# Will this change to a Trainium2 kernel pass its check?

The kernel runs 3 model parts in a row (beit, qwen317, starcoder3) on the 8 cores of one Trainium2 chip. It is written with Tile and Bass and kept as a source tree under src/, which a build step joins into one file. The check builds it, runs it in the instruction-level simulator with the race detector on, and compares the outputs with a reference. The source before the change passes.

## The change

~~~diff
--- a/src/beit/attn.py
+++ b/src/beit/attn.py
@@ -71,11 +71,13 @@
     mm.then_inc(s["a_o"], 1)
 def dve(k):
     nc, s = k.nc.vector, k.sem
-    for u in range(-2, UNITS):
-        if u + 2 < UNITS:
-            n = u + 2
+    def largest(n):
+        if n < UNITS:
             nc.wait_ge(s["a_s"], n + 1)
             nc.tensor_reduce(k.sb("b_nmax")[:, n : n + 1], banks(k, n)[:, 0:640], axis=FREE, op=MAX, negate=True).then_inc(s["a_max"], 1)
+    for u in range(-2, UNITS):
+        if u < 5:
+            largest(u + 2)
         if u >= 0:
             nc.wait_ge(s["a_exp"], u + 1)
             nc.reciprocal(k.sb("b_rec")[:, u : u + 1], k.sb("b_sum")[:, u : u + 1]).then_inc(s["a_rec"], 1)
@@ -87,6 +89,8 @@
                     nc.wait_ge(s["a_o"], TURN[u - 2] + 1)
                 n = MIXT.stop if u in TURN else MIXT.start
                 nc.tensor_copy(k.sb("b_pT")[:, u % 2, 0:n], k.bank_bf(6)[:, 0:n]).then_inc(s["a_pd"], 1)
+            if u >= 5:
+                largest(u + 2)
             if u - 1 in TURN:
                 out_dve(k, TURN[u - 1])
 def last_turn_dve(k, a):
@@ -123,8 +127,8 @@
                           scale=k.sb("b_rec")[:, n : n + 1]).then_inc(s["a_mix"], 1)
         if u - 2 in TURN:
             out_act(k, TURN[u - 2])
-def pool(k, slots):
-    for a in slots:
+def pool(k):
+    for a in range(TILES):
         k.nc.gpsimd.wait_ge(k.sem["a_od"], a + 1)
         k.nc.gpsimd.wait_ge(k.sem["a_oa"], a + 1)
         if a == EARLY:
--- a/src/beit/load.py
+++ b/src/beit/load.py
@@ -2,7 +2,7 @@
 from src.beit.config import EARLY, ORDER, SLOT, TILES
 from src.common.consts import VECS, column
 from src.common.kit import ADD, MUL
-WQKV, BV, TOEP, WUP, FILL, WDOWN, END = 2, 8, 9, 10, 11, 16, 17
+WQKV, BV, TOEP, WUP, FILL, WDOWN, END = 2, 8, 9, 10, 11, 15, 16
 X = (0, 1, 5, 6, 7)
 SEMS = ("b_pre", "b_ga", "b_own")
 OWN = 8 * 16
--- a/src/qwen/load.py
+++ b/src/qwen/load.py
@@ -2,9 +2,9 @@
 from src.common.kit import MUL
 WQ = FILL
 WKV = WQ + 1
-GATE_UP = (WKV + 2, WKV + 3, BEIT_END, BEIT_END + 2)
-WO = BEIT_END + 1
-WDOWN = BEIT_END + 3
+GATE_UP = (WKV + 2, BEIT_END, BEIT_END + 1, BEIT_END + 3)
+WO = BEIT_END + 2
+WDOWN = BEIT_END + 4
 END = WDOWN + 6
 SEMS = ("q_small_in", "q_gain")
 def projection(k, name, lo, n, credits):
@@ -13,12 +13,12 @@
     at = slice(half * 8, half * 8 + 8)
     return k.sb("q_wgu")[:, at, n, :], rows(k, f"qwen317_w_{('gate', 'up')[n]}")[:, at, :], credits
 def first_loads(k):
-    out = [projection(k, "q", 0, 256, None), projection(k, "k", 256, 128, None), projection(k, "v", 384, 128, None), gate_up(k, 0, 0, None), gate_up(k, 0, 1, None)]
+    out = [projection(k, "q", 0, 256, None), projection(k, "k", 256, 128, None), projection(k, "v", 384, 128, None), gate_up(k, 0, 0, None)]
     assert len(out) == BEIT_WDOWN - FILL
     return out
 def loads(k):
     summed, handed, mixed = (("a_in1", 48),), (("y_in0", 16), ("h_sent", 32)), (("o_in0", 16),)
-    out = [gate_up(k, 1, 0, summed), (k.sb("q_wo")[:], rows(k, "qwen317_w_o"), summed), gate_up(k, 1, 1, handed)]
+    out = [gate_up(k, 0, 1, summed), gate_up(k, 1, 0, summed), (k.sb("q_wo")[:], rows(k, "qwen317_w_o"), summed), gate_up(k, 1, 1, handed)]
     down = rows(k, "qwen317_w_down")
     out += [(k.sb("q_wdown")[:, m, :], down[:, m, :], handed if m < 3 else mixed) for m in range(6)]
     assert len(out) == END - BEIT_END
--- a/src/sections/first.py
+++ b/src/sections/first.py
@@ -19,10 +19,10 @@
     b_ln1.pe(k)
     b_attn.pe(k)
     b_attn.last_turn_pe(k, 3)
-    b_oproj.sum_pe(k, 0)
     b_attn.out_pe(k, 3)
     b_attn.last_turn_pe(k, 4)
     b_attn.out_pe(k, 4)
+    b_oproj.sum_pe(k, 0)
     b_oproj.turn_pe(k, 0)
     b_oproj.residual_pe(k, 0)
     consts.pe(k, 2)
@@ -65,9 +65,9 @@
     k.table(TABLE)
     b_attn.act(k)
     b_attn.out_act(k, 3)
+    b_attn.out_act(k, 4)
     b_oproj.root_act(k, 0)
     b_oproj.norm_act(k, 0)
-    b_attn.out_act(k, 4)
     b_oproj.root_act(k, 1)
     b_oproj.norm_act(k, 1)
     b_mlp.up_act(k, 0)
@@ -100,11 +100,11 @@
     b_ln1.dve(k)
     b_attn.dve(k)
     b_attn.last_turn_dve(k, 3)
-    b_oproj.add_dve(k, 0)
     b_attn.last_turn_dve(k, 4)
     b_attn.out_dve(k, 3)
+    b_attn.out_dve(k, 4)
+    b_oproj.add_dve(k, 0)
     b_oproj.norm_dve(k, 0)
-    b_attn.out_dve(k, 4)
     b_oproj.gain_dve(k, 0)
     b_oproj.residual_dve(k, 0)
     q_load.gains_dve(k)
@@ -147,9 +147,8 @@
     consts.pool(k)
     b_fold.scale_pool(k)
     b_oproj.residual_pool(k)
-    b_attn.pool(k, (0, 1, 2, 3))
+    b_attn.pool(k)
     b_oproj.pool(k, 0)
-    b_attn.pool(k, (4,))
     b_oproj.pool(k, 1)
     q_load.tables_pool(k)
     b_mlp.down_pool(k, 0)
~~~

## Review

The change moves the order of the DVE maxima, the joining of out stages 3 and 4, one weight slot count in beit/load.py and the order of qwen loads. This read asks how src/beit/attn.py sets the waits and banks of each stage.

~~~text
$ cat -n src/beit/attn.py | sed -n '1,80p'
1	from src.beit import load
2	from src.beit.config import EARLY, ORDER, TILES
3	from src.common import clock, consts, exchange, stream
4	from src.common.kit import ACT, FREE, MAX
5	UNITS, AHEAD = 2 * TILES, 3
6	SEMS = ("a_s", "a_max", "a_exp", "a_rec", "a_pt", "a_pd", "a_pa", "a_av", "a_mix", "a_t", "a_td", "a_o", "a_od", "a_oa", "a_sent")
7	REMOTE = ("a_in0", "a_in1")
8	SCORES = (0, 2, 4, 0, 2, 4, 0, 4, 0, 4)
9	OUT = (2, 2, 0, 4, 0)
10	ISSUE = {0: (3,), 1: (4,), 2: (5,), 3: (6,), 5: (7,), 6: (8,), 7: (9,)}
11	TURN = {4: 0, 6: 1, 8: 2}
12	MIXT = slice(640, 768)
13	def emptied(s, u):
14	    return (s["a_pa"], (u + 1) // 4) if u % 4 == 3 else (s["a_pd"], u + 1 - (u + 1) // 4)
15	def pe(k):
16	    nc, s, p, pT, v = k.nc.tensor, k.sem, k.sb("b_p"), k.sb("b_pT"), k.sb("b_v")
17	    clock.spin(k, 3, 3)
18	    nc.wait_ge(s["l_z"], 2)
19	    nc.wait_ge(s["l_qe"], 3 * TILES)
20	    nc.wait_ge(s["l_ve"], TILES)
21	    nc.wait_ge(s["c_d"], consts.VECS[1])
22	    stream.landed(k, nc, load.TOEP)
23	    for u in range(AHEAD):
24	        scores(k, u)
25	    for u in range(UNITS):
26	        nc.wait_ge(s["a_exp"], u + 1)
27	        if u:
28	            nc.wait_ge(*emptied(s, u - 1))
29	        for c in range(TILES):
30	            tr = nc.transpose(k.bank_bf(6)[:, c * 128 : (c + 1) * 128], p[:, u % AHEAD, c * 128 : (c + 1) * 128], k.sb("ident")[:])
31	        if u in TURN:
32	            nc.wait_ge(s["a_mix"], 2 * TURN[u] + 2)
33	            tr = nc.transpose(k.bank_bf(6)[:, MIXT], k.sb("b_mix")[:, TURN[u], :], k.sb("ident")[:])
34	        tr.then_inc(s["a_pt"], 1)
35	        for n in ISSUE.get(u, ()):
36	            scores(k, n)
37	        nc.wait_ge(*emptied(s, u))
38	        if u:
39	            nc.wait_ge(s["a_mix"], u)
40	        head = u % 2 * 64
41	        for c in range(TILES):
42	            mm = nc.matmul(k.bank(7)[:, 0:64], pT[:, u % 2, c * 128 : (c + 1) * 128], v[:, c, head : head + 64], start=c == 0, stop=c == TILES - 1)
43	        mm.then_inc(s["a_av"], 1)
44	        if u in TURN:
45	            out_pe(k, TURN[u])
46	def scores(k, u):
47	    nc, i, head = k.nc.tensor, ORDER[u // 2], u % 2
48	    ps, u0 = banks(k, u), 512 - 128 * i
49	    for lo, hi in ((0, 512), (512, 640)):
50	        nc.matmul(ps[:, lo:hi], k.sb("flip")[:], k.sb("b_toep")[:, head, u0 + lo : u0 + hi], start=True, stop=False)
51	        mm = nc.matmul(ps[:, lo:hi], k.sb("b_qT")[:, head, i * 128 : (i + 1) * 128], k.sb("b_kT")[:, lo:hi], start=False, stop=True)
52	    mm.then_inc(k.sem["a_s"], 1)
53	def banks(k, u):
54	    return k.bank(SCORES[u], 2)
55	def last_turn_pe(k, a):
56	    nc, s = k.nc.tensor, k.sem
57	    nc.wait_ge(s["a_mix"], 2 * a + 2)
58	    nc.wait_ge(s["a_td"], a - 3)
59	    nc.transpose(k.bank_bf(6)[:, MIXT], k.sb("b_mix")[:, a, :], k.sb("ident")[:]).then_inc(s["a_t"], 1)
60	def out_pe(k, a):
61	    nc, s = k.nc.tensor, k.sem
62	    if a == 0:
63	        nc.wait_ge(s["b_wol"], 1)
64	    if a >= 3:
65	        nc.wait_ge(s["a_td"], a - 2)
66	    if a in (1, 4):
67	        nc.wait_ge(s["a_od"], 1 if a == 1 else 3)
68	        nc.wait_ge(s["a_oa"], 1 if a == 1 else 3)
69	    for n in range(2):
70	        mm = nc.matmul(k.bank(OUT[a] + n), k.sb("b_pT")[:, int(a == 4), MIXT], k.sb("b_wol")[:, n * 512 : (n + 1) * 512], start=True, stop=True)
71	    mm.then_inc(s["a_o"], 1)
72	def dve(k):
73	    nc, s = k.nc.vector, k.sem
74	    for u in range(-2, UNITS):
75	        if u + 2 < UNITS:
76	            n = u + 2
77	            nc.wait_ge(s["a_s"], n + 1)
78	            nc.tensor_reduce(k.sb("b_nmax")[:, n : n + 1], banks(k, n)[:, 0:640], axis=FREE, op=MAX, negate=True).then_inc(s["a_max"], 1)
79	        if u >= 0:
80	            nc.wait_ge(s["a_exp"], u + 1)
~~~

The printed lines show SCORES at line 8, ISSUE at line 10, bank pair OUT at line 9, and waits of out_pe at lines 63 to 68. This read asks what dve, last_turn_dve, the act half and pool wait on and write.

~~~text
$ cat -n src/beit/attn.py | sed -n '72,150p'
72	def dve(k):
73	    nc, s = k.nc.vector, k.sem
74	    for u in range(-2, UNITS):
75	        if u + 2 < UNITS:
76	            n = u + 2
77	            nc.wait_ge(s["a_s"], n + 1)
78	            nc.tensor_reduce(k.sb("b_nmax")[:, n : n + 1], banks(k, n)[:, 0:640], axis=FREE, op=MAX, negate=True).then_inc(s["a_max"], 1)
79	        if u >= 0:
80	            nc.wait_ge(s["a_exp"], u + 1)
81	            nc.reciprocal(k.sb("b_rec")[:, u : u + 1], k.sb("b_sum")[:, u : u + 1]).then_inc(s["a_rec"], 1)
82	            if u % 4 != 3:
83	                nc.wait_ge(s["a_pt"], u + 1)
84	                if u >= 2:
85	                    nc.wait_ge(s["a_av"], u - 1)
86	                if u - 2 in TURN:
87	                    nc.wait_ge(s["a_o"], TURN[u - 2] + 1)
88	                n = MIXT.stop if u in TURN else MIXT.start
89	                nc.tensor_copy(k.sb("b_pT")[:, u % 2, 0:n], k.bank_bf(6)[:, 0:n]).then_inc(s["a_pd"], 1)
90	            if u - 1 in TURN:
91	                out_dve(k, TURN[u - 1])
92	def last_turn_dve(k, a):
93	    nc, s = k.nc.vector, k.sem
94	    nc.wait_ge(s["a_t"], a - 2)
95	    if a == 3:
96	        nc.wait_ge(s["a_o"], 3)
97	    nc.tensor_copy(k.sb("b_pT")[:, int(a == 4), MIXT], k.bank_bf(6)[:, MIXT]).then_inc(s["a_td"], 1)
98	def out_dve(k, a):
99	    k.nc.vector.wait_ge(k.sem["a_o"], a + 1)
100	    k.nc.vector.tensor_copy(k.sb("b_opart")[:, a, 0:512], k.bank(OUT[a])).then_inc(k.sem["a_od"], 1)
101	def out_act(k, a):
102	    k.nc.scalar.wait_ge(k.sem["a_o"], a + 1)
103	    k.nc.scalar.activation(k.sb("b_opart")[:, a, 512:1024], k.bank(OUT[a] + 1), ACT.Copy).then_inc(k.sem["a_oa"], 1)
104	def act(k):
105	    nc, s = k.nc.scalar, k.sem
106	    for u in range(UNITS + 2):
107	        if u < UNITS:
108	            nc.wait_ge(s["a_max"], u + 1)
109	            if u >= AHEAD:
110	                nc.wait_ge(s["a_pt"], u - AHEAD + 1)
111	            nc.activation(k.sb("b_p")[:, u % AHEAD, :], banks(k, u)[:, 0:640], ACT.Exp, bias=k.sb("b_nmax")[:, u : u + 1],
112	                          accum_out=k.sb("b_sum")[:, u : u + 1]).then_inc(s["a_exp"], 1)
113	        if 1 <= u <= UNITS and u % 4 == 0:
114	            n = u - 1
115	            nc.wait_ge(s["a_pt"], n + 1)
116	            nc.wait_ge(s["a_av"], n - 1)
117	            nc.activation(k.sb("b_pT")[:, 1, 0:640], k.bank_bf(6)[:, 0:640], ACT.Copy).then_inc(s["a_pa"], 1)
118	        if u >= 2:
119	            n = u - 2
120	            nc.wait_ge(s["a_av"], n + 1)
121	            nc.wait_ge(s["a_rec"], n + 1)
122	            nc.activation(k.sb("b_mix")[:, n // 2, n % 2 * 64 : n % 2 * 64 + 64], k.bank(7)[:, 0:64], ACT.Copy,
123	                          scale=k.sb("b_rec")[:, n : n + 1]).then_inc(s["a_mix"], 1)
124	        if u - 2 in TURN:
125	            out_act(k, TURN[u - 2])
126	def pool(k, slots):
127	    for a in slots:
128	        k.nc.gpsimd.wait_ge(k.sem["a_od"], a + 1)
129	        k.nc.gpsimd.wait_ge(k.sem["a_oa"], a + 1)
130	        if a == EARLY:
131	            k.nc.gpsimd.wait_ge(k.sem["a_in0"], EARLY * exchange.LANDED)
132	        g = int(a >= EARLY)
133	        exchange.scatter(k, k.sb(f"b_orecv{g}")[:, a - g * EARLY, :], k.sb("b_opart")[:, a, :], "R (S q) f -> S (R q) f", f"a_in{g}", "a_sent")
~~~

The maxima and out stages are one half of the change. This read asks in which order PE and ACT of src/sections/first.py run their stages before the change.

~~~text
$ cat -n src/sections/first.py | sed -n '1,80p'
1	from src.beit import attn as b_attn
2	from src.beit import fold as b_fold
3	from src.beit import ln1 as b_ln1
4	from src.beit import load as b_load
5	from src.beit import mlp as b_mlp
6	from src.beit import oproj as b_oproj
7	from src.beit import tail as b_tail
8	from src.common import clock, consts, stream
9	from src.common.counts import TABLE
10	from src.qwen import attn as q_attn
11	from src.qwen import load as q_load
12	from src.qwen import oproj as q_oproj
13	from src.qwen import qkv as q_qkv
14	def pe(k):
15	    k.nc.tensor.wait_ge(k.sem["c_pool"], 4)
16	    clock.spin(k, 3, 6)
17	    consts.pe(k, 0)
18	    clock.spin(k, 2, 3)
19	    b_ln1.pe(k)
20	    b_attn.pe(k)
21	    b_attn.last_turn_pe(k, 3)
22	    b_oproj.sum_pe(k, 0)
23	    b_attn.out_pe(k, 3)
24	    b_attn.last_turn_pe(k, 4)
25	    b_attn.out_pe(k, 4)
26	    b_oproj.turn_pe(k, 0)
27	    b_oproj.residual_pe(k, 0)
28	    consts.pe(k, 2)
29	    q_load.gains_pe(k)
30	    b_oproj.sum_pe(k, 1)
31	    b_mlp.up_pe(k, 0)
32	    b_oproj.turn_pe(k, 1)
33	    b_oproj.residual_pe(k, 1)
34	    b_mlp.down_pe(k, 0)
35	    b_mlp.down_pe(k, 1)
36	    b_mlp.up_pe(k, 1, {1: lambda: b_tail.reduce_pe(k, 0), 2: lambda: b_tail.square_pe(k, 0), 3: lambda: b_tail.reduce_pe(k, 1)})
37	    b_tail.square_pe(k, 1)
38	    b_mlp.down_pe(k, 2)
39	    q_qkv.pe(k, 0, 0, 16)
40	    q_qkv.pe(k, 1, 0, 4)
41	    q_attn.turn_pe(k, 0)
42	    q_qkv.pe(k, 1, 4, 6)
43	    q_attn.scores_pe(k, 0)
44	    q_qkv.pe(k, 1, 6, 14)
45	    q_attn.weights_pe(k, 0)
46	    q_qkv.pe(k, 1, 14, 15)
47	    q_attn.mix_pe(k, 0)
48	    q_qkv.pe(k, 1, 15, 16)
49	    q_oproj.pe(k, 0)
50	    b_mlp.down_pe(k, 3)
51	    q_attn.turn_pe(k, 1)
52	    q_attn.scores_pe(k, 1)
53	    q_oproj.sum_pe(k, 0)
54	    b_mlp.down_pe(k, 4, (0,))
55	    q_oproj.square_pe(k, 0)
56	    b_mlp.down_pe(k, 4, (1,))
57	    q_attn.weights_pe(k, 1)
58	    q_attn.mix_pe(k, 1)
59	    q_oproj.pe(k, 1)
60	def act(k):
61	    b_load.gains(k, k.nc.scalar)
62	    consts.loads(k, k.nc.scalar, 0)
63	    consts.loads(k, k.nc.scalar, 1, 0, 3)
64	    b_ln1.act(k)
65	    k.table(TABLE)
66	    b_attn.act(k)
67	    b_attn.out_act(k, 3)
68	    b_oproj.root_act(k, 0)
69	    b_oproj.norm_act(k, 0)
70	    b_attn.out_act(k, 4)
71	    b_oproj.root_act(k, 1)
72	    b_oproj.norm_act(k, 1)
73	    b_mlp.up_act(k, 0)
74	    b_mlp.down_act(k, 0)
75	    b_mlp.down_act(k, 1)
76	    b_mlp.up_act(k, 1, 0, 2)
77	    b_tail.square_act(k, 0)
78	    b_mlp.up_act(k, 1, 2, 3)
79	    b_tail.square_out(k, 0)
80	    b_mlp.up_act(k, 1, 3, 4)
~~~

The printed part of first.py shows sum_pe(0) at line 22 ahead of out_pe(3), and root_act(0) ahead of out_act(4). The largest(7) and largest(8) calls move behind the DVE pT copies of units 5 and 6, and largest(9) behind the reciprocal of unit 7, whose pT copy is on ACT; scores for them are issued at lines 35 to 36 before the emptied wait of line 37, so no block shows. Open: do banks of b_oproj collide with OUT, and do its waits order the new sequence?

~~~text
$ cat -n src/beit/oproj.py | sed -n '1,80p'
1	from src.beit import load
2	from src.beit.config import FT, GROUPS
3	from src.common import exchange, rows
4	from src.common.consts import column
5	from src.common.counts import ROOT_LN2, STAT_LN2
6	from src.common.kit import ACT, ADD, MUL, SUB
7	SEMS = ("o_p", "o_d", "o_a", "o_xb", "b_wol", "h_sent")
8	PE, DVE = 4, 9
9	REMOTE = ("h_in0", "h_in1")
10	SUMS, RESIDUAL = (2, 4), (2, 6)
11	HALF = 512
12	def count(g):
13	    return 16 * (GROUPS[g][1] - GROUPS[g][0])
14	def residual_pool(k):
15	    nc, s = k.nc.gpsimd, k.sem
16	    nc.wait_ge(s["b_own"], load.OWN)
17	    nc.tensor_tensor(k.sb("b_wol")[:], k.sb("b_wo")[:], k.sb("b_lsa")[:], MUL).then_inc(s["b_wol"], 1)
18	    n = count(1)
19	    nc.tensor_tensor(k.sb("b_xb1")[:], k.sb("b_bo")[:], k.sb("b_lsa")[0:n], MUL).then_inc(s["o_xb"], 1)
20	    for g in (0, 1):
21	        nc.wait_ge(s["o_xb"], g + 1)
22	        nc.tensor_tensor(k.sb(f"b_xb{g}")[:], k.sb("b_xb1")[0 : count(g)], k.sb(f"b_xown{g}")[:], ADD).then_inc(s["o_xb"], 1)
23	def sum_pe(k, g):
24	    nc, s, (lo, hi), n = k.nc.tensor, k.sem, GROUPS[g], count(g)
25	    nc.wait_ge(s[f"a_in{g}"], (hi - lo) * exchange.LANDED)
26	    nc.wait_ge(s["a_od"], 4 if g else 2)
27	    nc.wait_ge(s["a_oa"], 4 if g else 2)
28	    for h in range(2):
29	        for a in range(hi - lo):
30	            mm = nc.matmul(k.bank(SUMS[g] + h)[0:n, :], k.sb("pickw")[:, 64 - 16 * a : 64 - 16 * a + n], k.sb(f"b_orecv{g}")[:, a, h * HALF : (h + 1) * HALF], start=a == 0, stop=a == hi - lo - 1)
31	        mm.then_inc(s["o_p"], 1)
32	def turn_pe(k, g):
33	    nc, s, n = k.nc.tensor, k.sem, count(g)
34	    nc.wait_ge(s["a_mix"], 10)
35	    nc.wait_ge(s["o_d"], DVE * g + 6)
36	    nc.wait_ge(s["o_a"], g + 1)
37	    for j in range(FT):
38	        t = nc.transpose(k.bank_bf(7)[:, j * n : (j + 1) * n], k.sb(f"b_h2{g}")[:, j * 128 : (j + 1) * 128], k.sb("ident")[0:n, 0:n])
39	    t.then_inc(s["o_p"], 1)
40	def residual_pe(k, g):
41	    nc, s, n = k.nc.tensor, k.sem, count(g)
42	    for j in range(FT):
43	        t = nc.transpose(k.bank(RESIDUAL[g])[:, j * n : (j + 1) * n], k.sb(f"b_x1{g}")[:, j * 128 : (j + 1) * 128], k.sb("ident32")[0:n, 0:n])
44	    t.then_inc(s["o_p"], 1)
45	def small(k, g):
46	    n = count(g)
47	    return k.sb("b_bn")[0:n, g], k.sb("b_mv")[0:n, g], k.sb("b_rs")[0:n, 2 * g : 2 * g + 2]
48	def add_dve(k, g):
49	    nc, s, x1, n = k.nc.vector, k.sem, k.sb(f"b_x1{g}"), count(g)
50	    bn, mv, _ = small(k, g)
51	    nc.wait_ge(s["o_xb"], 2 + g)
52	    for h in range(2):
53	        at = slice(h * HALF, (h + 1) * HALF)
54	        nc.wait_ge(s["o_p"], PE * g + h + 1)
55	        nc.tensor_tensor(x1[:, at], k.bank(SUMS[g] + h)[0:n, :], k.sb(f"b_xb{g}")[:, at], ADD).then_inc(s["o_d"], 1)
56	        nc.wait_ge(s["o_d"], DVE * g + 2 * h + 1)
57	        nc.bn_stats(out=bn[:, h, :], in_=x1[:, at]).then_inc(s["o_d"], 1)
58	    nc.wait_ge(s["o_d"], DVE * g + 4)
59	    nc.bn_aggr(out=mv, in_=bn).then_inc(s["stat"], 1)
60	def root_act(k, g):
61	    nc, s = k.nc.scalar, k.sem
62	    _, mv, rs = small(k, g)
63	    nc.wait_ge(s["stat"], STAT_LN2 + g + 1)
64	    rows.inverse_root(k, rs[:, 0:1], mv[:, 1:2], ROOT_LN2 + g, k.sb("eps6")[0 : count(g)])
65	def norm_dve(k, g):
66	    nc, s, x1 = k.nc.vector, k.sem, k.sb(f"b_x1{g}")
67	    _, mv, rs = small(k, g)
68	    nc.wait_ge(s["root"], ROOT_LN2 + g + 1)
69	    nc.scalar_tensor_tensor(rs[:, 1:2], mv[:, 0:1], -1.0, rs[:, 0:1], MUL, MUL).then_inc(s["o_d"], 1)
70	    nc.tensor_scalar(k.sb(f"b_h2{g}")[:, 0:HALF], x1[:, 0:HALF], mv[:, 0:1], rs[:, 0:1], SUB, MUL).then_inc(s["o_d"], 1)
71	def norm_act(k, g):
72	    nc, s = k.nc.scalar, k.sem
73	    _, _, rs = small(k, g)
74	    nc.wait_ge(s["o_d"], DVE * g + 5)
75	    nc.activation(k.sb(f"b_h2{g}")[:, HALF:], k.sb(f"b_x1{g}")[:, HALF:], ACT.Identity, bias=rs[:, 1:2], scale=rs[:, 0:1]).then_inc(s["o_a"], 1)
76	def gain_dve(k, g):
77	    nc, s, n = k.nc.vector, k.sem, count(g)
78	    nc.wait_ge(s["o_p"], PE * g + 3)
79	    turned = k.bank_bf(7)[:, 0 : FT * n].rearrange("p (j t) -> p j t", t=n)
80	    gain, bias = (column(k, f"beit_{name}_m", 0, FT).unsqueeze(2).to_broadcast([128, FT, n]) for name in ("g", "b"))
~~~

The banks of b_oproj are 2 and 3 for sum 0, 4 and 5 for sum 1, RESIDUAL 2 and 6, and 7 in turn_pe, and sum_pe(0) at lines 25 to 27 waits for a_in0 and two a_od and a_oa. The diff also moves gate_up(0, 1) past the BEIT loads, and load indexes change meaning. This grep asks where src uses stream and the load indexes GATE_UP, BEIT_END, BEIT_WDOWN and WKV.

~~~text
$ grep -rnE 'stream\.|GATE_UP|BEIT_END|BEIT_WDOWN|load\.WDOWN|load\.END|load\.WO|load\.FILL|WKV' src
src/qwen/mlp.py:9:    down, down_load, part, recv = "q_wdown", load.WDOWN, "q_part", "q_recv"
src/qwen/mlp.py:14:        for n in load.GATE_UP:
src/qwen/mlp.py:15:            stream.landed(k, nc, n)
src/qwen/load.py:1:from src.beit.load import END as BEIT_END, FILL, WDOWN as BEIT_WDOWN, rows
src/qwen/load.py:4:WKV = WQ + 1
src/qwen/load.py:5:GATE_UP = (WKV + 2, WKV + 3, BEIT_END, BEIT_END + 2)
src/qwen/load.py:6:WO = BEIT_END + 1
src/qwen/load.py:7:WDOWN = BEIT_END + 3
src/qwen/load.py:17:    assert len(out) == BEIT_WDOWN - FILL
src/qwen/load.py:24:    assert len(out) == END - BEIT_END
src/qwen/qkv.py:19:            for n in (load.WQ, load.WKV, load.WKV + 1):
src/qwen/qkv.py:20:                stream.landed(k, nc, n)
src/qwen/oproj.py:12:        stream.landed(k, nc, load.WO)
src/main.py:31:LOCAL = [*stream.names(), *counts.SEMS, *consts.SEMS, *b_load.SEMS, *b_fold.SEMS, *b_ln1.SEMS, *b_attn.SEMS, *b_oproj.SEMS, *b_mlp.SEMS, *b_tail.SEMS,
src/sections/first.py:169:    stream.issue(k, b_load.first_loads(k), 0)
src/sections/first.py:171:    stream.issue(k, q_load.first_loads(k), b_load.FILL)
src/sections/first.py:174:    stream.issue(k, b_load.down_load(k), b_load.WDOWN)
src/sections/first.py:175:    stream.issue(k, q_load.loads(k), b_load.END, b_load.END)
src/sections/second.py:105:    stream.issue(k, s_load.loads(k), s_load.WUP, s_load.WUP)
src/common/mlp.py:40:                stream.landed(k, nc, M.down_load + m)
src/beit/mlp.py:14:        stream.landed(k, nc, load.WUP)
src/beit/mlp.py:38:        stream.landed(k, nc, load.WDOWN)
src/beit/attn.py:22:    stream.landed(k, nc, load.TOEP)
src/beit/fold.py:10:        stream.landed(k, engine, load.WQKV + m)
src/beit/fold.py:51:    stream.landed(k, nc, load.BV)
src/beit/ln1.py:12:            stream.landed(k, nc, load.X[i])
src/star/mlp.py:17:    down, down_load, part, recv = "s_wdown", load.WDOWN, "s_part", "s_recv"
src/star/mlp.py:35:        stream.landed(k, nc, load.BUP)
src/star/mlp.py:42:            stream.landed(k, nc, load.WUP + j // load.GROUP)
src/star/mlp.py:54:    stream.landed(k, nc, load.BDOWN)
~~~

The indexes add up on the printed lines: four first loads for 15 minus 11, ten later ones for 26 minus 16. This grep asks what src/common/stream.py does with credits, semaphores and position.

~~~text
$ grep -rnE . src/common/stream.py
1:from src.common.sems import RING
2:RUN = 512
3:def names():
4:    return [f"ring{n}" for n in range(RING)]
5:def issue(k, loads, first, first_short=1 << 30):
6:    sp = k.nc.sync
7:    for n, (out, src, credit) in enumerate(loads, first):
8:        if n >= RING:
9:            sp.wait_ge(k.sem[f"ring{n % RING}"], 16 * (n // RING))
10:        long = n >= first_short and len(src.shape) == 2 and src.shape[1] > RUN
11:        for name, count in credit or ():
12:            sp.wait_ge(k.sem[name], count)
13:        sp.dma_start(out=out, in_=src, max_dma_last_dim=RUN if long else None).then_inc(k.sem[f"ring{n % RING}"], 16)
14:def landed(k, engine, n):
15:    engine.wait_ge(k.sem[f"ring{n % RING}"], 16 * (n // RING + 1))
~~~

RING is imported from src/common/sems.py; loads wait for the previous load on the same ring, and GATE_UP is waited whole in src/qwen/mlp.py lines 14 to 15. Memory hazard: q_wgu, q_wqkv, b_wdown may lie where BEIT tiles live. This grep asks where these tiles are placed.

~~~text
$ grep -rnE 'q_wgu|q_wo\b|b_wdown|q_wdown|b_orecv|b_opart|b_pT|b_h2|b_x1[^n]|b_p\b|b_wqkv|b_wup' src
src/qwen/mlp.py:9:    down, down_load, part, recv = "q_wdown", load.WDOWN, "q_part", "q_recv"
src/qwen/mlp.py:23:        mm = nc.matmul(k.bank(u % 2), k.sb(f"q_hx{a}")[:, j, :], k.sb("q_wgu")[:, j, :, c * CHUNK : (c + 1) * CHUNK], start=j == 0, stop=j == FT - 1)
src/qwen/plan.py:6:    weights, end = stack(W2, ("q_wqkv", (128, 16, 512), BF), ("q_wo", (128, 2, 2048), BF), ("q_wgu", (128, 16, 2, 768), BF), ("q_wdown", (128, 6, 2048), BF))
src/qwen/load.py:14:    return k.sb("q_wgu")[:, at, n, :], rows(k, f"qwen317_w_{('gate', 'up')[n]}")[:, at, :], credits
src/qwen/load.py:21:    out = [gate_up(k, 1, 0, summed), (k.sb("q_wo")[:], rows(k, "qwen317_w_o"), summed), gate_up(k, 1, 1, handed)]
src/qwen/load.py:23:    out += [(k.sb("q_wdown")[:, m, :], down[:, m, :], handed if m < 3 else mixed) for m in range(6)]
src/qwen/oproj.py:23:            mm = nc.matmul(k.bank(4 + c), k.sb("q_mixT")[:, a, g, :], k.sb("q_wo")[:, g, c * 512 : (c + 1) * 512], start=g == 0, stop=g == 1)
src/beit/mlp.py:21:            rhs = k.sb(f"b_h2T_all{g}")[:, :, j, :].rearrange("p r (a q) -> p a r q", q=16)
src/beit/mlp.py:22:            mm = nc.matmul(k.bank(m)[:, 0 : (hi - lo) * 128], k.sb("b_wup")[:, j, m * 128 : (m + 1) * 128], rhs, start=j == 0, stop=j == FT - 1)
src/beit/mlp.py:52:            mm = nc.matmul(k.bank(PAIR[a] + n), k.sb(f"b_hidT{g}")[:, m, t * 128 : (t + 1) * 128], k.sb("b_wdown")[:, m, n * 512 : (n + 1) * 512], start=m == 0, stop=m == MT - 1)
src/beit/attn.py:16:    nc, s, p, pT, v = k.nc.tensor, k.sem, k.sb("b_p"), k.sb("b_pT"), k.sb("b_v")
src/beit/attn.py:70:        mm = nc.matmul(k.bank(OUT[a] + n), k.sb("b_pT")[:, int(a == 4), MIXT], k.sb("b_wol")[:, n * 512 : (n + 1) * 512], start=True, stop=True)
src/beit/attn.py:89:                nc.tensor_copy(k.sb("b_pT")[:, u % 2, 0:n], k.bank_bf(6)[:, 0:n]).then_inc(s["a_pd"], 1)
src/beit/attn.py:97:    nc.tensor_copy(k.sb("b_pT")[:, int(a == 4), MIXT], k.bank_bf(6)[:, MIXT]).then_inc(s["a_td"], 1)
src/beit/attn.py:100:    k.nc.vector.tensor_copy(k.sb("b_opart")[:, a, 0:512], k.bank(OUT[a])).then_inc(k.sem["a_od"], 1)
src/beit/attn.py:103:    k.nc.scalar.activation(k.sb("b_opart")[:, a, 512:1024], k.bank(OUT[a] + 1), ACT.Copy).then_inc(k.sem["a_oa"], 1)
src/beit/attn.py:111:            nc.activation(k.sb("b_p")[:, u % AHEAD, :], banks(k, u)[:, 0:640], ACT.Exp, bias=k.sb("b_nmax")[:, u : u + 1],
src/beit/attn.py:117:            nc.activation(k.sb("b_pT")[:, 1, 0:640], k.bank_bf(6)[:, 0:640], ACT.Copy).then_inc(s["a_pa"], 1)
src/beit/attn.py:133:        exchange.scatter(k, k.sb(f"b_orecv{g}")[:, a - g * EARLY, :], k.sb("b_opart")[:, a, :], "R (S q) f -> S (R q) f", f"a_in{g}", "a_sent")
src/beit/plan.py:5:    weights, _ = stack(W1, ("b_toep", (128, 2, 1152), BF), ("b_wqkv", (128, 3, 8, 128), BF), ("b_wo", (128, 1024), BF), ("b_wol", (128, 1024), BF))
src/beit/plan.py:6:    weights3, _ = stack(W1 + 27_136, ("b_wup", (128, 8, 512), BF), ("b_wdown", (128, 4, 1024), BF))
src/beit/plan.py:9:    weights2, _ = stack(ACTS + 40_960, ("b_p", (128, 3, 640), BF))
src/beit/plan.py:13:                      ("b_pT", (128, 2, 768), BF), ("b_mix", (128, 5, 128), BF), ("b_gb", (128, 2, 8), BF), ("b_g32", (128, 8), F32))
src/beit/plan.py:16:    mlp, end = stack(ACTS, ("b_h2T_all0", (128, 8, 8, 32), BF), ("b_h2T_all1", (128, 8, 8, 48), BF), ("b_recv", (128, 5, 1024), BF), ("b_part", (128, 5, 1024), BF),
src/beit/plan.py:20:    opart, _ = stack(ACTS + 30_720, ("b_opart", (128, 5, 1024), BF))
src/beit/plan.py:21:    orecv, _ = stack(ACTS + 14_336, ("b_orecv1", (128, 3, 1024), BF))
src/beit/plan.py:22:    group, end = stack(W2 + 74_752, ("b_orecv0", (128, 2, 1024), BF), ("b_x10", (32, 1024), F32), ("b_xb0", (32, 1024), F32), ("b_xown0", (32, 1024), BF), ("b_h20", (32, 1024), BF),
src/beit/plan.py:23:                       ("b_h21", (48, 1024), BF), ("b_h2T0", (128, 8, 32), BF), ("b_h2T1", (128, 8, 48), BF), ("b_h2s0", (128, 8, 32), F32), ("b_h2s1", (128, 8, 48), F32))
src/beit/plan.py:25:    keep, end = stack(ACTS + 40_960, ("b_x11", (48, 1024), F32), ("b_xb1", (48, 1024), F32), ("b_bo", (48, 1024), BF),
src/beit/fold.py:17:            nc.tensor_scalar(k.sb("b_wf")[:, :, j, :], k.sb("b_wqkv")[:, :, j, :], k.sb("b_g32")[:, j : j + 1], 0.0, MUL, ADD).then_inc(s["w_pool"], 1)
src/beit/fold.py:23:        nc.activation(k.sb("b_wf")[:, :, j, :], k.sb("b_wqkv")[:, :, j, :], ACT.Copy, scale=k.sb("b_g32")[:, j : j + 1]).then_inc(s["w_act"], 1)
src/beit/fold.py:25:    nc, s, w, b = k.nc.tensor, k.sem, k.sb("b_wqkv"), k.sb("b_gb")[:, 1, :]
src/beit/load.py:10:    x, wq = k.ins["beit_x"], k.sb("b_wqkv")
src/beit/load.py:17:    out.append((k.sb("b_wup")[:], rows(k, "beit_w_up"), None))
src/beit/load.py:31:    return [(k.sb("b_wdown")[:], rows(k, "beit_w_down"), (("l_qe", 15), ("l_ve", 5)))]
src/beit/oproj.py:30:            mm = nc.matmul(k.bank(SUMS[g] + h)[0:n, :], k.sb("pickw")[:, 64 - 16 * a : 64 - 16 * a + n], k.sb(f"b_orecv{g}")[:, a, h * HALF : (h + 1) * HALF], start=a == 0, stop=a == hi - lo - 1)
src/beit/oproj.py:38:        t = nc.transpose(k.bank_bf(7)[:, j * n : (j + 1) * n], k.sb(f"b_h2{g}")[:, j * 128 : (j + 1) * 128], k.sb("ident")[0:n, 0:n])
src/beit/oproj.py:43:        t = nc.transpose(k.bank(RESIDUAL[g])[:, j * n : (j + 1) * n], k.sb(f"b_x1{g}")[:, j * 128 : (j + 1) * 128], k.sb("ident32")[0:n, 0:n])
src/beit/oproj.py:49:    nc, s, x1, n = k.nc.vector, k.sem, k.sb(f"b_x1{g}"), count(g)
src/beit/oproj.py:66:    nc, s, x1 = k.nc.vector, k.sem, k.sb(f"b_x1{g}")
(45 lines in all)
~~~

This read asks what lies at the ACTS offsets of b_opart, b_orecv1 and b_h2T_all0.

~~~text
$ cat -n src/beit/plan.py | sed -n '1,50p'
1	from src.common.arena import stack
2	from src.common.kit import BF, F32
3	from src.common.layout import ACTS, TAIL, W1, W2
4	def plan():
5	    weights, _ = stack(W1, ("b_toep", (128, 2, 1152), BF), ("b_wqkv", (128, 3, 8, 128), BF), ("b_wo", (128, 1024), BF), ("b_wol", (128, 1024), BF))
6	    weights3, _ = stack(W1 + 27_136, ("b_wup", (128, 8, 512), BF), ("b_wdown", (128, 4, 1024), BF))
7	    folded, _ = stack(W1 + 35_328, ("b_wf", (128, 3, 8, 128), BF), ("b_bvb", (128, 128), F32), ("b_vrow", (1, 128), F32), ("b_one", (1, 128), F32),
8	                      ("b_kb", (128, 1), F32))
9	    weights2, _ = stack(ACTS + 40_960, ("b_p", (128, 3, 640), BF))
10	    packs, _ = stack(ACTS + 55_296, ("vec_rows0", (128, 128), BF), ("vec_rows1", (128, 128), BF))
11	    first, _ = stack(ACTS, ("b_x", (128, 5, 1024), BF), ("b_hT", (128, 8, 640), BF))
12	    attn, end = stack(ACTS + 20_480, ("b_qT", (128, 2, 640), BF), ("b_kT", (128, 640), BF), ("b_v", (128, 5, 128), BF),
13	                      ("b_pT", (128, 2, 768), BF), ("b_mix", (128, 5, 128), BF), ("b_gb", (128, 2, 8), BF), ("b_g32", (128, 8), F32))
14	    assert end <= ACTS + 30_720
15	    ring, _ = stack(ACTS + 30_720, ("b_h", (128, 5, 1024), BF))
16	    mlp, end = stack(ACTS, ("b_h2T_all0", (128, 8, 8, 32), BF), ("b_h2T_all1", (128, 8, 8, 48), BF), ("b_recv", (128, 5, 1024), BF), ("b_part", (128, 5, 1024), BF),
17	                     ("b_hidT1", (128, 4, 384), BF), ("b_hidT0", (128, 4, 256), BF))
18	    late, end = stack(ACTS + 39_168, ("b_ylate", (128, 3, 8, 16), F32))
19	    assert end <= ACTS + 40_960
20	    opart, _ = stack(ACTS + 30_720, ("b_opart", (128, 5, 1024), BF))
21	    orecv, _ = stack(ACTS + 14_336, ("b_orecv1", (128, 3, 1024), BF))
22	    group, end = stack(W2 + 74_752, ("b_orecv0", (128, 2, 1024), BF), ("b_x10", (32, 1024), F32), ("b_xb0", (32, 1024), F32), ("b_xown0", (32, 1024), BF), ("b_h20", (32, 1024), BF),
23	                       ("b_h21", (48, 1024), BF), ("b_h2T0", (128, 8, 32), BF), ("b_h2T1", (128, 8, 48), BF), ("b_h2s0", (128, 8, 32), F32), ("b_h2s1", (128, 8, 48), F32))
24	    assert end <= ACTS
25	    keep, end = stack(ACTS + 40_960, ("b_x11", (48, 1024), F32), ("b_xb1", (48, 1024), F32), ("b_bo", (48, 1024), BF),
26	                      ("b_lsa", (128, 1024), BF))
27	    keep2, end = stack(ACTS + 56_576, ("b_bv", (1, 128), BF), ("b_xown1", (48, 1024), BF), ("b_bn", (128, 5, 2, 6), F32), ("b_mv", (128, 5, 2), F32), ("b_rs", (128, 5), F32),
28	                      ("b_nmax", (128, 10), F32), ("b_sum", (128, 10), F32), ("b_rec", (128, 10), F32), ("b_q8", (128, 1), F32),
29	                      ("b_bdl", (128, 8), F32), ("b_lsmT", (128, 8), F32), ("b_xbT", (128, 5, 8, 16), F32), ("b_y0T", (128, 5, 128), BF),
30	                      ("b_ytmp", (128, 2, 8, 16), F32), ("b_ysq", (128, 2, 128), BF), ("b_y0", (128, 5, 128), BF))
31	    assert end <= TAIL, end - ACTS
32	    return weights + weights3 + late + keep2 + weights2 + packs + folded + first + attn + ring + mlp + opart + orecv + group + keep
~~~

q_wgu and q_wdown stand in one W2 stack on line 6. This read asks what else src/qwen/plan.py puts at W2 or ACTS.

~~~text
$ cat -n src/qwen/plan.py | sed -n '1,40p'
1	from src.common import mlp
2	from src.common.arena import stack
3	from src.common.kit import BF, F32
4	from src.common.layout import ACTS, TAIL, W1, W2
5	def plan():
6	    weights, end = stack(W2, ("q_wqkv", (128, 16, 512), BF), ("q_wo", (128, 2, 2048), BF), ("q_wgu", (128, 16, 2, 768), BF), ("q_wdown", (128, 6, 2048), BF))
7	    assert end == ACTS
8	    early, end = stack(TAIL, ("q_ss", (16, 2), F32), ("q_ss_all", (128, 2), F32), ("q_cs", (128, 2, 2, 64), BF), ("q_gn", (128, 2, 128), BF))
9	    attn, end = stack(W1, ("q_hT0", (128, 16, 128), BF), ("q_hT1", (128, 16, 128), BF), ("q_rope", (128, 2, 3, 2, 64), F32),
10	                      ("q_qk", (128, 2, 3, 128), BF), ("q_qkT", (128, 2, 3, 128), BF), ("q_junk", (128, 3, 128), BF), ("q_v", (128, 2, 128), BF), ("q_p", (128, 2, 2, 256), BF),
11	                      ("q_pT", (128, 2, 4, 128), BF), ("q_small", (128, 64), F32))
12	    assert end <= W1 + 27_136
13	    attn2, _ = stack(W1, ("q_opart", (128, 2, 2048), BF))
14	    attn3, end = stack(ACTS + 45_568, ("b_hg", (128, 2, 256), BF), ("q_mixT", (128, 2, 2, 128), BF))
15	    attn4, end = stack(ACTS + 49_152, ("q_tab", (128, 2, 2, 3, 2, 64), F32))
16	    rows, _ = stack(W2 + 73_728, ("vec_rows2", (128, 128), BF), ("q_gnrow", (1, 256), BF))
17	    wide = [row for name in ("q_h_all", "q_h2_all") for row in stack(ACTS, (f"{name}0", (128, 8, 256), BF))[0] + stack(ACTS + 33_792, (f"{name}1", (128, 8, 256), BF))[0]]
18	    recv, _ = stack(ACTS + 4_096, ("q_recv_o", (128, 2, 2048), BF))
19	    recv2, _ = stack(ACTS + 4_096, ("q_recv", (128, 2, 2048), BF))
20	    inputs = stack(ACTS + 20_480, ("q_hx0", (128, 16, 128), BF))[0] + stack(ACTS + 26_624, ("q_hx1", (128, 16, 128), BF))[0]
21	    tok, _ = stack(TAIL + 64, ("m_tok", (128, 2, 256), BF))
22	    part, _ = stack(ACTS + 12_288, ("q_part", (128, 2, 2048), BF))
23	    acts, end = stack(ACTS + 40_960, ("q_x1T", (128, 2, 256), F32), ("q_h2T", (128, 2, 256), BF), ("q_y1T", (128, 2, 384), BF), ("q_y1", (128, 2, 256), BF),
24	                      *mlp.ROWS, ("r_sq", (128, 2, 256), F32), ("r_g", (128, 2, 256), F32), ("r_tok", (128, 2, 64), F32), ("r_rs", (128, 2, 16), F32),
25	                      ("s_mom", (128, 2, 48), F32), ("s_h", (128, 2, 256), BF))
26	    assert end <= ACTS + 58_880, end - ACTS
27	    return weights + early + attn + attn2 + attn3 + attn4 + rows + recv + recv2 + wide + inputs + tok + part + acts
~~~

Banks 0 and 1 hold out stage 4 until its copies. This read asks which waits up_pe(0) has before it writes banks 0 to 3.

~~~text
$ cat -n src/beit/mlp.py | sed -n '1,80p'
1	from src.beit import load
2	from src.beit.config import EARLY, FT, GROUPS, MT, TILES
3	from src.beit.oproj import DVE
4	from src.common import clock, exchange, stream
5	from src.common.consts import VECS, column
6	from src.common.kit import ACT
7	SEMS = ("u_m", "u_g", "d_o", "d_ed", "d_ea", "d_sent")
8	REMOTE = ("d_in0", "d_in1", "d_in2")
9	PAIR = (4, 6, 6, 6, 4)
10	def up_pe(k, g, after=None):
11	    nc, s, (lo, hi) = k.nc.tensor, k.sem, GROUPS[g]
12	    if g == 0:
13	        clock.spin(k, 3, 8)
14	        stream.landed(k, nc, load.WUP)
15	        nc.wait_ge(s["o_d"], DVE)
16	    nc.wait_ge(s[f"h_in{g}"], exchange.LANDED)
17	    for m in range(MT):
18	        if g:
19	            nc.wait_ge(s["u_g"], m + 1)
20	        for j in range(FT):
21	            rhs = k.sb(f"b_h2T_all{g}")[:, :, j, :].rearrange("p r (a q) -> p a r q", q=16)
22	            mm = nc.matmul(k.bank(m)[:, 0 : (hi - lo) * 128], k.sb("b_wup")[:, j, m * 128 : (m + 1) * 128], rhs, start=j == 0, stop=j == FT - 1)
23	        mm.then_inc(s["u_m"], 1)
24	        if after and m in after:
25	            after[m]()
26	def up_act(k, g, m0=0, m1=MT):
27	    nc, s, (lo, hi) = k.nc.scalar, k.sem, GROUPS[g]
28	    if g == 0:
29	        nc.wait_ge(s["a_sent"], exchange.SENT * TILES)
30	    for m in range(m0, m1):
31	        nc.wait_ge(s["u_m"], MT * g + m + 1)
32	        nc.activation(k.sb(f"b_hidT{g}")[:, m, :], k.bank(m)[:, 0 : (hi - lo) * 128], ACT.Gelu_apprx_tanh, bias=column(k, "beit_b_up", m)).then_inc(s["u_g"], 1)
33	def down_pe(k, a, halves=(0, 1)):
34	    nc, s = k.nc.tensor, k.sem
35	    g = int(a >= EARLY)
36	    t = a - GROUPS[g][0]
37	    if a == 0:
38	        stream.landed(k, nc, load.WDOWN)
39	        nc.wait_ge(s["o_d"], DVE + 4)
40	    if a == 1:
41	        nc.wait_ge(s["o_d"], 2 * DVE)
42	        nc.wait_ge(s["c_d"], VECS[2])
43	    for n in halves:
44	        beit, qwen = (("d_ed", "x_ed"), ("d_ea", "x_ea"))[n]
45	        if EARLY <= a < TILES - 1:
46	            nc.wait_ge(s[beit], a)
47	        if a > EARLY:
48	            nc.wait_ge(s[qwen], 2)
49	        for m in range(MT):
50	            if n == 0 and t == 0:
51	                nc.wait_ge(s["u_g"], MT * g + m + 1)
52	            mm = nc.matmul(k.bank(PAIR[a] + n), k.sb(f"b_hidT{g}")[:, m, t * 128 : (t + 1) * 128], k.sb("b_wdown")[:, m, n * 512 : (n + 1) * 512], start=m == 0, stop=m == MT - 1)
53	        mm.then_inc(s["d_o"], 1)
54	def down_dve(k, a):
55	    nc, s = k.nc.vector, k.sem
56	    nc.wait_ge(s["d_o"], 2 * a + 1)
57	    nc.tensor_copy(k.sb("b_part")[:, a, 0:512], k.bank(PAIR[a])).then_inc(s["d_ed"], 1)
58	def down_act(k, a):
59	    nc, s = k.nc.scalar, k.sem
60	    nc.wait_ge(s["d_o"], 2 * a + 2)
61	    nc.activation(k.sb("b_part")[:, a, 512:1024], k.bank(PAIR[a] + 1), ACT.Copy).then_inc(s["d_ea"], 1)
62	def down_pool(k, a):
63	    k.nc.gpsimd.wait_ge(k.sem["d_ed"], a + 1)
64	    k.nc.gpsimd.wait_ge(k.sem["d_ea"], a + 1)
65	    exchange.scatter(k, k.sb("b_recv")[:, a, :], k.sb("b_part")[:, a, :], "R (S q) f -> S (R q) f", f"d_in{min(a, EARLY)}", "d_sent")
~~~

The printed plan shows q_wgu at W2 bytes 24576 to 73728 with the BEIT group from 74752 and rows from 73728, so nothing there meets the gate half. This grep asks for RING and the shape of the semaphore file.

~~~text
$ grep -rnE . src/common/sems.py
1:RING = 6
2:def take(tc, local, remote):
3:    sems = {name: tc.alloc_semaphore(name) for name in local}
4:    sems |= {name: tc.alloc_semaphore(name, fresh=True) for name in remote}
5:    return sems
~~~

RING is 6, and load 15 waits for load 9 while load 16 waits for load 10, both issued earlier. Values in the BEIT config are still open. This read asks for EARLY, ORDER, SLOT and GROUPS.

~~~text
$ cat -n src/beit/config.py | sed -n '1,30p'
1	T, D, FF = 640, 1024, 512
2	TILES, FT, MT = T // 128, D // 128, FF // 128
3	OWN = 80
4	ORDER = (3, 4, 0, 1, 2)
5	SLOT = {tile: a for a, tile in enumerate(ORDER)}
6	EARLY = 2
7	GROUPS = ((0, EARLY), (EARLY, TILES))
~~~

The printed lines do not show a limit on queued remote sends, so this point stays open. Does the check agree that the changed kernel passes?

## Verdict

1. Maxima 7 and 8 move behind the DVE pT copies of units 5 and 6, and maximum 9 behind the reciprocal of unit 7, whose pT copy is on ACT. attn.py lines 34 to 37 issue those scores after the unit's transposes and before its emptied wait, so no cycle arises. Exp still waits for a_max (line 108) and PE for a_exp (line 26) before banks are reused.
2. Loads: b_wdown becomes 15 and END 16; Qwen gets 14, 16, 17 and 19 for GATE_UP, 18 for WO, 20 for WDOWN. Both asserts hold (4 and 10), and END stays 26. With RING 6 each wait names an earlier load. The delayed half lies within q_wgu's W2 bytes 24576 to 73728, below the rows at 73728 and the group at 74752, and qwen/mlp.py lines 14 to 15 wait for all four.
3. sum_pe(0) now follows out_pe(4). Out 4 waits for a_td 2, which the copy of last_turn_dve(4) supplies, and for a_od 3 and a_oa 3, which the copies of out 2 supply; none of them needs the sum. Banks are 4 and 5 for out 3, 0 and 1 for out 4, 2 and 3 for the sum. DVE and ACT keep 3 before 4, so sum_pe(1) with count 4 still covers out 3.
4. Pool sends row 4 before b_oproj.pool(k, 0). The a_in0 wait at a == 2 precedes it and guards b_orecv1 over b_hT; up_act still waits for five sends before b_hidT covers b_opart.
5. The weightiest risk, a cycle through the exchange, does not arise: rows 0 and 1 leave without a remote wait. A limit on queued sends stays open, likely harmless.

Forecast: passes.

## The check

~~~text
tile_stack_beit_qwen317_starcoder3.py: 37 modules, 1873 lines
Relative error of output 0 in the simulator: 3.492e-03
Relative error of output 1 in the simulator: 4.886e-03
Relative error of output 2 in the simulator: 5.511e-03
1 passed
~~~

## What the pass rests on

The check passed, so the forecast held. The order of out stage 3 is now tight: out_pe(3) directly follows its last transpose on PE, with no sum_pe(0) between. Does removing the a_td wait for stage 3 alone let PE read b_pT before the DVE copy is ordered?

The a_td wait of attn.py lines 64 and 65 orders the PE read of b_pT slot 0, MIXT, after the DVE copy of line 97. That copy itself waits for a_t 1 and a_o 3, and the other waits of out_pe concern stages 0, 1 and 4. Without the wait for stage 3, PE can read the row of stage 2 while DVE replaces it, so the race detector should report the pair.

~~~diff
--- a/src/beit/attn.py
+++ b/src/beit/attn.py
@@ -61,7 +61,7 @@
     nc, s = k.nc.tensor, k.sem
     if a == 0:
         nc.wait_ge(s["b_wol"], 1)
-    if a >= 3:
+    if a >= 4:
         nc.wait_ge(s["a_td"], a - 2)
     if a in (1, 4):
         nc.wait_ge(s["a_od"], 1 if a == 1 else 3)
~~~

Likely a data race: the race detector should name a RaceCondition on b_pT between the PE matmul of out_pe(3) and the DVE copy of last_turn_dve(3).

~~~text
tile_stack_beit_qwen317_starcoder3.py: 37 modules, 1873 lines
E   concourse.bass_interp.WorkerRaceCondition: Worker process crashed during simulation: 1 (exit code 1), 2 (exit code 1), 3 (exit code 1), 4 (exit code 1), 5 (exit code 1), 6 (exit code 1), 7 (exit code 1), 8 (exit code 1)
E   Worker 1 raised bass_rust.RaceCondition: Single-core race (core 0)
E   WRITE(timed_kernel/b_pT_148) without proper synchronization with prior op READ(timed_kernel/b_pT_148) which is PE instruction #355, but this WRITE is only synchronized with PE instructions through #353.
E   Prior Instruction I-1092 :  PE Matmult out=[dt.float32@psum_all_set+2560:[[4096, 128], [1, 512]]] in=[dt.bfloat16@timed_kernel/b_wol_115_set+512:[[1024, 128], [1, 512]], dt.bfloat16@timed_kernel/b_pT_148_set+640:[[1536, 128], [1, 128]]] start_tensor_calc=True stop_tensor_calc=True tile_size=(128, 128) tile_position=(0, 0)  update:S[a_o]++1 layer=timed_kernel
E   Current Instruction I-2421 : DVE TensorCopy wait:S[a_o]>=3 out=[dt.bfloat16@timed_kernel/b_pT_148_set+640:[[1536, 128], [1, 128]]] in=[dt.bfloat16@psum_all_set+6784:[[8192, 128], [1, 128]]]  update:S[a_td]++1 layer=timed_kernel
E   Prior READ AP: PhysicalAccessPattern(ap=[[1536, 128], [1, 128]], offset=640, dtype=dt.bfloat16, dynamic_ap_info=None, memref='timed_kernel/b_pT_148', memsetref='timed_kernel/b_pT_148_set', shape_register=None, bass_ap=None)
E   Current WRITE AP: PhysicalAccessPattern(ap=[[1536, 128], [1, 128]], offset=640, dtype=dt.bfloat16, dynamic_ap_info=None, memref='timed_kernel/b_pT_148', memsetref='timed_kernel/b_pT_148_set', shape_register=None, bass_ap=None)
E   Shadow view of prior READ:461
E   Shadow view of current WRITE:461
E   Prior Instruction Traceback:
E     File "test_sim_stack_beit_qwen317_starcoder3.py", line 1161, in test_tile_stack_beit_qwen317_starcoder3
E       _rtest()
E     File "test_sim_stack_beit_qwen317_starcoder3.py", line 867, in test_tile_stack_beit_qwen317_starcoder3
E       _ret = tile_stack_beit_qwen317_starcoder3_kernel(tc, ins, outs)
E     File "src/main.py:56, in tile_stack_beit_qwen317_starcoder3_kernel
E       sections_first__pe(k)
E     File "src/sections/first.py:22, in sections_first__pe
E       beit_attn__out_pe(k, 3)
E     File "src/beit/attn.py:70, in beit_attn__out_pe
E       mm = nc.matmul(k.bank(beit_attn__OUT[a] + n), k.sb("b_pT")[:, int(a == 4), beit_attn__MIXT], k.sb("b_wol")[:, n * 512 : (n + 1) * 512], start=True, stop=True)
E   Current Instruction Traceback:
E     File "test_sim_stack_beit_qwen317_starcoder3.py", line 1161, in test_tile_stack_beit_qwen317_starcoder3
E       _rtest()
E     File "test_sim_stack_beit_qwen317_starcoder3.py", line 867, in test_tile_stack_beit_qwen317_starcoder3
E       _ret = tile_stack_beit_qwen317_starcoder3_kernel(tc, ins, outs)
E     File "src/main.py:60, in tile_stack_beit_qwen317_starcoder3_kernel
E       sections_first__dve(k)
E     File "src/sections/first.py:102, in sections_first__dve
E       beit_attn__last_turn_dve(k, 3)
E     File "src/beit/attn.py:101, in beit_attn__last_turn_dve
E       nc.tensor_copy(k.sb("b_pT")[:, int(a == 4), beit_attn__MIXT], k.bank_bf(6)[:, beit_attn__MIXT]).then_inc(s["a_td"], 1)
E   caused by RuntimeError: in instruction I-2421: OpDebugInfo(OpDebugInfoData { op_name: None, tensorizer_id: None, filename: Some("tile_stack_beit_qwen317_starcoder3.py"), lineno: Some(306), bass_funcname: Some("beit_attn__last_turn_dve"), kernel_name: Some("test_tile_stack_beit_qwen317_starcoder3:timed_kernel"), 
E   (The other workers' errors are in this exception's `raised`, and on stderr.)
1 failed
~~~

## Why

The changed kernel passed. In src/beit/attn.py, out_pe(3) waits for a_td 1, which last_turn_dve(3) increments with its copy into b_pT slot 0, columns MIXT, and then reads those columns. The change removes sum_pe(0) from between last_turn_pe(3) and out_pe(3) but keeps this wait. With the wait removed for stage 3 alone, the race detector raised a RaceCondition: the DVE write was synchronized with PE instructions only through #353, while the matmul reading b_pT was #355. The runs do not isolate the moved maxima, the later sum, the renumbered loads or the Pool order. In these runs, out stage 3 held with the a_td wait ordering its matmul after the DVE copy into b_pT, and failed in the changed order without it.

Read before the verdict: src/beit/attn.py:1-80, src/beit/attn.py:72-150, src/sections/first.py:1-80, src/beit/oproj.py:1-80, src/beit/plan.py:1-50, src/qwen/plan.py:1-40, src/beit/mlp.py:1-80, src/beit/config.py:1-30.
